# Will this change to a Trainium2 kernel pass its check?

The kernel runs 3 model parts in a row (persimmon, moonl, qwen317) on the 8 cores of one Trainium2 chip. It is written with Tile and Bass and kept as a source tree under src/, which a build step joins into one file. The check builds it, runs it in the instruction-level simulator with the race detector on, and compares the outputs with a reference. The source before the change passes.

## The change

~~~diff
--- a/src/common/attend.py
+++ b/src/common/attend.py
@@ -23,7 +23,7 @@
     def __init__(self, job, view):
         m = job.mem
         self.job, self.view = job, view
-        self.score_banks = Ring([m.banks[0:2], m.banks[2:4]])
+        self.score_pairs, self.score_banks = Ring([m.banks[0:2], m.banks[2:4]]), m.ring(*view.score_banks)
         self.flip_banks, self.mix_bank = m.ring(4, 5), m.banks[6]
         self.out_banks, self.late_banks = m.ring(7), m.ring(7, 0, 1, 2, 3)
         self.third_banks = m.ring(3)
@@ -59,8 +59,9 @@
             yield self.output(self.late_banks)
     def scores(self, u):
         job, pe = self.job, self.job.pe
-        banks = self.score_banks.next()
-        u.pair, u.banks = banks[0].pair, banks if u.keys > 512 else banks[:1]
+        u.banks = self.score_pairs.next() if u.keys > 512 else [self.score_banks.next()]
+        u.pair = u.banks[0].pair
+        u.s = u.pair[:, : u.keys] if u.keys > 512 else u.banks[0].f32[:, : u.keys]
         job.touch(u.pair, job.mem.table16, *self.view.operands[0])
         hold(pe, *(b.free for b in u.banks), *self.view.score_marks(u.tile))
         for start in range(0, u.keys, 512):
@@ -68,14 +69,14 @@
             terms = self.view.score_terms(u.head, u.tile, slice(start, stop))
             for j, (q, k) in enumerate(terms):
                 ends = stop < u.keys and j == len(terms) - 1
-                pe.matmul(u.pair[:, start:stop], q, k, start=j == 0, stop=ends)
-        u.scored = job.P.tick(pe.matmul(u.pair[:, u.keys - 128 : u.keys], job.ident, job.causal, start=False, stop=True))
+                pe.matmul(u.s[:, start:stop], q, k, start=j == 0, stop=ends)
+        u.scored = job.P.tick(pe.matmul(u.s[:, u.keys - 128 : u.keys], job.ident, job.causal, start=False, stop=True))
     def soften(self, u):
         job = self.job
         u.probs, room = self.probs.next(), self.rooms.next()
         top, u.total = room[:, 0:1], room[:, 1:2]
         job.touch(u.pair, self.room, u.probs.t)
-        u.p, s = u.probs.t[:, : u.keys], u.pair[:, : u.keys]
+        u.p, s = u.probs.t[:, : u.keys], u.s
         hold(job.dve, u.scored)
         maxed = job.V.tick(job.dve.tensor_reduce(top, s, AX.X, Op.max, negate=True))
         hold(job.act, maxed, u.probs.free)
--- a/src/moonl/attention.py
+++ b/src/moonl/attention.py
@@ -5,6 +5,7 @@
 class View:
     prefix, heads, chunks, chunks_a_step = "m_", HEADS, 3, 3
     dve_copies = maximum_last = True
+    score_banks = 0, 1, 2
     def __init__(self, job, marks):
         self.job, self.mem, self.marks = job, job.mem, marks
         m = job.mem
--- a/src/persimmon/attention.py
+++ b/src/persimmon/attention.py
@@ -3,6 +3,7 @@
 class View:
     prefix, heads, chunks, chunks_a_step = "p_", HEADS, 4, 1
     dve_copies = False
+    score_banks = 0, 2
     maximum_last = False
     def __init__(self, job):
         self.job, self.mem = job, job.mem
--- a/src/persimmon/middle.py
+++ b/src/persimmon/middle.py
@@ -8,7 +8,7 @@
 def blocks_of(ap, n):
     return ap[:, : BLOCKS * n].rearrange("p (k r) -> p k r", k=BLOCKS)
 def sum_columns(job, group, banks):
-    m, act, dve, tiles = job.mem, job.act, job.dve, GROUPS[group]
+    m, act, tiles = job.mem, job.act, GROUPS[group]
     half, first, width = tiles[0] // 3, RUN * (tiles[0] % 3), RUN * len(tiles) * BLOCKS
     rows, received, res = getattr(m, f"rows{half}"), [getattr(m, f"recv{t}") for t in tiles], getattr(m, f"resP{group}")
     job.touch(rows, res, m.sumsP)
@@ -20,22 +20,25 @@
     hold(act, full)
     for i, bank in enumerate(banks):
         cut = slice(share * i, share * i + share)
-        copied = job.A.tick(act.activation(m.sumsP[:, cut], bank.f32[:, :share], Act.Copy))
-    hold(dve, copied)
-    for i, bank in enumerate(banks):
-        bank.free = job.V.tick(dve.tensor_copy(flat[:, share * i : share * i + share], bank.f32[:, :share]))
-    return copied, bank.free
-def center(job, group, summed, bank):
-    m, act, dve, n, (copied, kept) = job.mem, job.act, job.dve, RUN * len(GROUPS[group]), summed
-    res, sums, centered = getattr(m, f"resP{group}"), blocks_of(m.sumsP, n), blocks_of(m.centeredP, n)
-    job.touch(res, m.sumsP, m.centeredP, m.squaresP, m.scaledP, m.vec_cols, bank.pair)
-    full = totals(job, lambda k: sums[:, k, :], BLOCKS, n, bank, copied)
-    hold(dve, full, kept)
-    mean = over_blocks(bank.f32[:, :n], BLOCKS)
-    bank.free = job.V.tick(dve.scalar_tensor_tensor(centered, mean, -1.0 / WIDTH, res[:], Op.mult, Op.add))
-    hold(act, bank.free)
+        act.activation(m.sumsP[:, cut], bank.f32[:, :share], Act.Copy)
+        bank.free = job.A.tick(act.activation(flat[:, cut], bank.f32[:, :share], Act.Copy))
+    return bank.free
+def mean(job, group, copied, bank):
+    m, n = job.mem, RUN * len(GROUPS[group])
+    sums = blocks_of(m.sumsP, n)
+    job.touch(m.sumsP, m.meansP)
+    hold(job.act, totals(job, lambda k: sums[:, k, :], BLOCKS, n, bank, copied))
+    bank.free = job.A.tick(job.act.activation(m.meansP[:, :n], bank.f32[:, :n], Act.Copy, scale=-1.0 / WIDTH))
+    return bank.free
+def center(job, group, totalled):
+    m, act, dve, n = job.mem, job.act, job.dve, RUN * len(GROUPS[group])
+    res, centered = getattr(m, f"resP{group}"), blocks_of(m.centeredP, n)
+    job.touch(res, m.centeredP, m.squaresP, m.scaledP, m.meansP, m.vec_cols)
+    hold(dve, totalled)
+    last = job.V.tick(dve.tensor_tensor(centered, res[:], over_blocks(m.meansP[:, :n], BLOCKS), Op.add))
+    hold(act, last)
     squared = job.A.tick(act.activation(m.squaresP[:, : BLOCKS * n], m.centeredP[:, : BLOCKS * n], Act.Square))
-    hold(dve, bank.free)
+    hold(dve, last)
     gain = over_rows(all_columns(job, "persimmon_g_m", BLOCKS), n)
     return squared, job.V.tick(dve.tensor_tensor(blocks_of(m.scaledP, n), centered, gain, Op.mult))
 def root(job, group, centered, bank):
--- a/src/persimmon/plan.py
+++ b/src/persimmon/plan.py
@@ -55,6 +55,7 @@
     for name, dtype, at in (("sums", BF16, 162816), ("squares", BF16, 164352), ("centered", F32, 165888), ("scaled", F32, 168960)):
         put(f"{name}P", (128, 768), dtype, at, (1, 4))
     put("rootsP", (128, 48), F32, 172032, (1, 4))
+    put("meansP", (128, 48), F32, 172224, (1, 4))
     for i in range(2):
         put(f"relu{i}", (128, 384), F32, 151552 + 1536 * i, (3, 4))
     attend.place(mem, "p_", 173056, (1, 2))
--- a/src/persimmon/program.py
+++ b/src/persimmon/program.py
@@ -57,12 +57,13 @@
         with job.section():
             summed = middle.sum_columns(job, group, [m.banks[5]])
             advance(steps, 1)
-            centered = middle.center(job, group, summed, m.banks[4])
+            totalled = middle.mean(job, group, summed, m.banks[4])
             advance(steps, 1)
-            rooted = middle.root(job, group, centered, m.banks[5])
+            centered = middle.center(job, group, totalled)
             advance(steps, 1)
+            rooted = middle.root(job, group, centered, m.banks[4])
+            rows = tile(t)
             normed = middle.norm(job, group, rooted)
-            rows = tile(t)
         x.scatter(received[t][:], rows[:])
         x.gather(getattr(m, f"gathered{group}")[:], normed[:])
     with job.section():
@@ -74,7 +75,7 @@
         up.blocks(0, range(0, 4))
         summed = middle.sum_columns(job, 2, m.banks[6:8])
         up.blocks(0, range(4, 5))
-        centered = middle.center(job, 2, summed, m.banks[4])
+        centered = middle.center(job, 2, middle.mean(job, 2, summed, m.banks[4]))
         up.blocks(0, range(5, 6))
         normed = middle.norm(job, 2, middle.root(job, 2, centered, m.banks[5]))
     x.gather(m.gathered2[:, :, :8], normed[:, :8])
~~~

## Review

The diff moves short score rows from bank pairs to a ring of single banks named by view.score_banks in src/common/attend.py. Which lines of that file take the other banks, free the score banks, and order a new score matmul against the readers of the previous one?

~~~text
$ cat -n src/common/attend.py | sed -n '1,80p'
1	from concourse import mybir
2	from src.common.arena import BF16, F32
3	from src.common.order import Ring, Slot, hold
4	Op, Act = mybir.AluOpType, mybir.ActivationFunctionType
5	AX = mybir.AxisListType
6	def place(mem, prefix, at, phases):
7	    for i in range(2):
8	        mem.place(f"{prefix}probs{i}", (128, 768), BF16, at + 1536 * i, phases)
9	        mem.place(f"{prefix}probsT{i}", (128, 768), BF16, at + 3072 + 1536 * i, phases)
10	        mem.place(f"{prefix}mixT{i}", (128, 256), BF16, at + 6144 + 512 * i, phases)
11	    mem.place(f"{prefix}soft_room", (128, 8), F32, at + 7168, phases)
12	def advance(steps, n):
13	    for _ in range(n):
14	        assert next(steps) is None
15	def finish(steps):
16	    while (done := next(steps)) is None:
17	        pass
18	    return done
19	class Unit:
20	    def __init__(self, tile, head):
21	        self.tile, self.head, self.keys = tile, head, 128 * (tile + 1)
22	class Attention:
23	    def __init__(self, job, view):
24	        m = job.mem
25	        self.job, self.view = job, view
26	        self.score_banks = Ring([m.banks[0:2], m.banks[2:4]])
27	        self.flip_banks, self.mix_bank = m.ring(4, 5), m.banks[6]
28	        self.out_banks, self.late_banks = m.ring(7), m.ring(7, 0, 1, 2, 3)
29	        self.third_banks = m.ring(3)
30	        pair = lambda name: Ring([Slot(getattr(m, f"{view.prefix}{name}{i}")) for i in range(2)])
31	        self.probs, self.flips, self.mixes = pair("probs"), pair("probsT"), pair("mixT")
32	        self.room = getattr(m, f"{view.prefix}soft_room")
33	        self.rooms = Ring([self.room[:, 2 * i : 2 * i + 2] for i in range(4)])
34	        self.chunks, self.copies = [], []
35	    def tiles(self, tiles, send):
36	        units = [Unit(t, h) for t in tiles for h in range(self.view.heads)]
37	        n = len(units)
38	        last = self.view.maximum_last
39	        for i in range(-2, n + 1):
40	            if i + 2 < n:
41	                self.scores(units[i + 2])
42	            if 0 <= i + 1 < n and not last:
43	                self.soften(units[i + 1])
44	            done = [self.output(self.out_banks)] if len(self.chunks) > 1 and self.view.chunks_a_step > 1 else []
45	            if 0 <= i < n:
46	                self.flip(units[i])
47	            if i >= 1:
48	                self.mix(units[i - 1])
49	            if 0 <= i + 1 < n and last:
50	                self.soften(units[i + 1])
51	            if self.chunks:
52	                done.append(self.output(self.out_banks))
53	            if self.chunks and self.view.chunks_a_step > 2:
54	                done.append(self.output(self.third_banks if i > 3 else self.out_banks))
55	            if i >= 1 and units[i - 1].head == self.view.heads - 1:
56	                self.collect(units[i - 1], send())
57	            yield done[-1] if done else None
58	        while self.chunks:
59	            yield self.output(self.late_banks)
60	    def scores(self, u):
61	        job, pe = self.job, self.job.pe
62	        banks = self.score_banks.next()
63	        u.pair, u.banks = banks[0].pair, banks if u.keys > 512 else banks[:1]
64	        job.touch(u.pair, job.mem.table16, *self.view.operands[0])
65	        hold(pe, *(b.free for b in u.banks), *self.view.score_marks(u.tile))
66	        for start in range(0, u.keys, 512):
67	            stop = min(start + 512, u.keys)
68	            terms = self.view.score_terms(u.head, u.tile, slice(start, stop))
69	            for j, (q, k) in enumerate(terms):
70	                ends = stop < u.keys and j == len(terms) - 1
71	                pe.matmul(u.pair[:, start:stop], q, k, start=j == 0, stop=ends)
72	        u.scored = job.P.tick(pe.matmul(u.pair[:, u.keys - 128 : u.keys], job.ident, job.causal, start=False, stop=True))
73	    def soften(self, u):
74	        job = self.job
75	        u.probs, room = self.probs.next(), self.rooms.next()
76	        top, u.total = room[:, 0:1], room[:, 1:2]
77	        job.touch(u.pair, self.room, u.probs.t)
78	        u.p, s = u.probs.t[:, : u.keys], u.pair[:, : u.keys]
79	        hold(job.dve, u.scored)
80	        maxed = job.V.tick(job.dve.tensor_reduce(top, s, AX.X, Op.max, negate=True))
~~~

Line 65 makes the tensor engine hold each taken bank's free tick before line 71 writes; line 54 also takes bank 3 for later outputs. From these lines: where is a score bank's free tick set after line 80, relative to the next score at line 41, and how do flip, mix and output guard their banks?

~~~text
$ cat -n src/common/attend.py | sed -n '80,150p'
80	        maxed = job.V.tick(job.dve.tensor_reduce(top, s, AX.X, Op.max, negate=True))
81	        hold(job.act, maxed, u.probs.free)
82	        u.exped = job.A.tick(job.act.activation(u.p, s, Act.Exp, bias=top, accum_out=u.total))
83	        for bank in u.banks:
84	            bank.free = u.exped
85	    def flip(self, u):
86	        job, dve, pe = self.job, self.job.dve, self.job.pe
87	        hold(dve, u.exped)
88	        inverted = job.V.tick(dve.reciprocal(u.total, u.total))
89	        hold(dve, inverted)
90	        ready = job.V.tick(dve.tensor_scalar(u.p, u.p, u.total, None, Op.mult))
91	        u.bank = self.flip_banks.next()
92	        job.touch(u.bank.pair, self.room, u.probs.t, job.mem.table16)
93	        hold(pe, ready, u.bank.free)
94	        for k in range(u.tile + 1):
95	            cut = slice(128 * k, 128 * k + 128)
96	            last = pe.transpose(u.bank.b16[:, cut], u.p[:, cut], job.ident)
97	        u.probs.free = u.turned = job.P.tick(last)
98	    def mix(self, u):
99	        job, pe, view = self.job, self.job.pe, self.view
100	        u.flips = self.flips.next()
101	        job.touch(u.flips.t, self.mix_bank.pair, u.bank.pair, *view.operands[1])
102	        hold(job.dve, u.turned, u.flips.free)
103	        u.bank.free = job.V.tick(job.dve.tensor_copy(u.flips.t[:, : u.keys], u.bank.b16[:, : u.keys]))
104	        hold(pe, u.bank.free, *view.value_marks(u.tile))
105	        if u.head == 0:
106	            hold(pe, self.mix_bank.free)
107	        rows, cols = view.mix_place(u.head)
108	        for k in range(u.tile + 1):
109	            flipped = u.flips.t[:, 128 * k : 128 * k + 128]
110	            last = pe.matmul(self.mix_bank.f32[rows, cols], view.values(u.head, k), flipped, start=k == 0, stop=k == u.tile)
111	        u.flips.free = u.mixed = job.P.tick(last)
112	    def collect(self, u, out):
113	        job, slot = self.job, self.mixes.next()
114	        job.touch(slot.t, self.mix_bank.pair)
115	        hold(job.act, u.mixed, slot.free)
116	        self.mix_bank.free = job.A.tick(job.act.activation(slot.t[:], self.mix_bank.f32[:, :256], Act.Copy))
117	        self.chunks = [(u.tile, slot, self.mix_bank.free, out, n) for n in range(self.view.chunks)]
118	    def output(self, banks):
119	        job, pe, view = self.job, self.job.pe, self.view
120	        tile, slot, mixed, out, n = self.chunks.pop(0)
121	        bank, cut = banks.next(), slice(512 * n, 512 * n + 512)
122	        job.touch(bank.pair, slot.t, out, *view.operands[2])
123	        hold(pe, mixed, bank.free, *view.out_marks)
124	        for k in range(2):
125	            last = pe.matmul(bank.f32, slot.t[:, 128 * k : 128 * k + 128], view.out_weights(k, cut), start=k == 0, stop=k == 1)
126	        slot.free = self.read = job.P.tick(last)
127	        if (banks is self.late_banks or view.dve_copies) and n % 2:
128	            hold(job.dve, slot.free)
129	            bank.free = job.V.tick(job.dve.tensor_copy(out[:, cut], bank.f32))
130	        else:
131	            hold(job.act, slot.free)
132	            bank.free = job.A.tick(job.act.activation(out[:, cut], bank.f32, Act.Copy))
133	        self.copies.append(bank.free)
134	        if n == view.chunks - 1:
135	            copies, self.copies = self.copies, []
136	            return tile, out, copies
~~~

Lines 83-84 free the score bank in soften, which line 43 or 50 runs after line 41 has issued the next score, so two consecutive units need disjoint banks, also where the keys cross 512. From view.heads, the Attention class and its tiles method: what are HEADS and the tile orders for each view?

~~~text
$ grep -rnE 'HEADS|Attention\(|\.tiles\(|score_banks|attention\.|attend\.|third_banks' src
src/ending.py:67:        attend.turn(job, flip_bank)
src/ending.py:74:        scored = attend.scores(job, m.banks[5])
src/ending.py:75:        softened = attend.soften(job, m.banks[5], scored)
src/ending.py:76:        divided = attend.divide(job, softened)
src/ending.py:79:        attend.flip_weights(job, flip_bank, divided)
src/ending.py:82:        mixed = attend.values(job, m.banks[5])
src/handover.py:18:                attention.silence_copy(job)
src/handover.py:65:    steps = attention.begin(job, projection.marks).tiles(ORDER, job.send_rows)
src/moonl/config.py:2:HEADS, PLAIN, TURNED, VALUE = 2, 128, 64, 128
src/moonl/project.py:4:from src.moonl.config import BLOCKS, HALVES, HEADS, LATENT_BLOCKS, PLAIN, SCALE, TILES, TURNED
src/moonl/project.py:27:    for h in range(HEADS):
src/moonl/project.py:62:        for h in range(HEADS):
src/moonl/project.py:78:        for h in range(HEADS):
src/moonl/project.py:105:        for h in range(HEADS):
src/moonl/project.py:111:        values = m.wlift[:].rearrange("p k (h e) -> p k h e", h=HEADS)
src/moonl/plan.py:43:    attend.place(mem, "m_", 173056, (8, 8))
src/moonl/attention.py:4:from src.moonl.config import HEADS, VALUE
src/moonl/attention.py:6:    prefix, heads, chunks, chunks_a_step = "m_", HEADS, 3, 3
src/moonl/attention.py:36:    return Attention(job, View(job, marks))
src/common/attend.py:26:        self.score_banks = Ring([m.banks[0:2], m.banks[2:4]])
src/common/attend.py:29:        self.third_banks = m.ring(3)
src/common/attend.py:54:                done.append(self.output(self.third_banks if i > 3 else self.out_banks))
src/common/attend.py:62:        banks = self.score_banks.next()
src/persimmon/config.py:2:HEADS, HEAD, TURN = 4, 64, 16
src/persimmon/config.py:3:COLS = HEADS * HEAD
src/persimmon/plan.py:60:    attend.place(mem, "p_", 173056, (1, 2))
src/persimmon/attention.py:2:from src.persimmon.config import HEAD, HEADS
src/persimmon/attention.py:4:    prefix, heads, chunks, chunks_a_step = "p_", HEADS, 4, 1
src/persimmon/attention.py:25:    return Attention(job, View(job))
src/persimmon/program.py:18:        steps = attention.begin(job).tiles(range(6), job.send_rows)
~~~

Moonl has two heads and runs tiles(ORDER) from src/handover.py:65; Persimmon has four heads over range(6), line 18 of its program. Those lines did not show the value of ORDER, which fixes the sequence of the ring 0, 1, 2 against the pairs. Where is ORDER set, and what does it hold?

~~~text
$ grep -rnE '\bORDER\b' src
src/handover.py:3:from src.moonl.config import ORDER
src/handover.py:65:    steps = attention.begin(job, projection.marks).tiles(ORDER, job.send_rows)
src/moonl/config.py:6:ORDER = (0, 1, 4, 3, 2)
src/moonl/program.py:3:from src.moonl.config import ORDER, WIDTH
src/moonl/program.py:12:    for t in ORDER[:3]:
src/moonl/program.py:20:    scatter(ORDER[3], rows)
src/moonl/program.py:26:    scatter(ORDER[4], rows)
~~~

ORDER is 0, 1, 4, 3, 2, so with two heads the fourth short unit (tile 1, head 1) takes bank 0 again from ring 0, 1, 2, and the first 640-key unit takes banks 0 and 1. What do Ring, hold and tick do: is any wait added beyond those handed in?

~~~text
$ cat -n src/common/order.py | sed -n '1,80p'
1	from typing import NamedTuple
2	class Mark(NamedTuple):
3	    sem: object
4	    n: int
5	class Clock:
6	    def __init__(self, tc, name):
7	        self.sem, self.n = tc.alloc_semaphore(name), 0
8	    def tick(self, inst):
9	        inst.then_inc(self.sem, 1)
10	        self.n += 1
11	        return Mark(self.sem, self.n)
12	    def last(self):
13	        return Mark(self.sem, self.n)
14	class Known:
15	    counts = {}
16	    @classmethod
17	    def nothing(cls):
18	        cls.counts = {}
19	def hold(engine, *marks):
20	    latest = {}
21	    for m in marks:
22	        if m is not None and m.n > Known.counts.get((id(engine), id(m.sem)), 0):
23	            if id(m.sem) not in latest or m.n > latest[id(m.sem)].n:
24	                latest[id(m.sem)] = m
25	    for key, m in latest.items():
26	        Known.counts[id(engine), key] = m.n
27	        engine.wait_ge(m.sem, m.n)
28	class Ring:
29	    def __init__(self, items):
30	        self.items, self.k = list(items), 0
31	    def next(self):
32	        self.k += 1
33	        return self.items[(self.k - 1) % len(self.items)]
34	class Slot:
35	    def __init__(self, t):
36	        self.t, self.free = t, None
~~~

Lines 64 and 77 of src/common/attend.py pass u.pair to job.touch, and lines 63 and 71 use banks by pair; whether that adds an order is still to be seen. Where are touch, section, the bank pairs and ring defined in src/?

~~~text
$ grep -rnE 'def (touch|section|ring|send_rows|place)|banks =|\.pair =|class (Bank|Job|Mem|Arena)|tile_critical|no_sync|skip_' src
src/handover.py:76:        projection.banks, projection.swap_banks = m.ring(0, 1, 7), m.ring(4)
src/qwen317/plan.py:9:def place(mem):
src/moonl/config.py:14:def places(tiles):
src/moonl/mlp.py:9:        self.job, self.banks = job, m.ring(0, 1, 2, 3)
src/moonl/mlp.py:18:            slot, fulls, banks = self.silus.next(), [], [self.banks.next() for _ in range(2)]
src/moonl/project.py:34:        self.job, self.banks, self.swap_banks = job, m.ring(0, 1, 2, 3), m.ring(4, 5)
src/moonl/plan.py:17:def place(mem):
src/common/arena.py:7:class Bank:
src/common/arena.py:9:        self.pair = pair
src/common/arena.py:13:class Arena:
src/common/arena.py:18:        self.banks = [Bank(self.pairs[i // 2], i % 2) for i in range(8)]
src/common/arena.py:19:    def place(self, name, shape, dtype, at, phases):
src/common/arena.py:34:    def ring(self, *numbers):
src/common/job.py:6:class Job:
src/common/job.py:25:    def section(self):
src/common/job.py:27:        with self.tc.tile_critical(done=self.done):
src/common/job.py:33:    def send_rows(self):
src/common/job.py:36:    def touch(self, *tensors):
src/common/attend.py:6:def place(mem, prefix, at, phases):
src/common/attend.py:26:        self.score_banks = Ring([m.banks[0:2], m.banks[2:4]])
src/common/attend.py:28:        self.out_banks, self.late_banks = m.ring(7), m.ring(7, 0, 1, 2, 3)
src/common/attend.py:29:        self.third_banks = m.ring(3)
src/common/attend.py:62:        banks = self.score_banks.next()
src/common/attend.py:63:        u.pair, u.banks = banks[0].pair, banks if u.keys > 512 else banks[:1]
src/persimmon/mlp.py:9:        self.job, self.banks = job, m.ring(0, 1, 2, 3)
src/persimmon/mlp.py:45:        banks = [self.take(group) for _ in which]
src/persimmon/plan.py:11:def place(mem):
src/build.py:181:    def place(name):
~~~

Marks are plain tick counts, hold adds only the marks handed in, and touch and section lie in src/common/job.py. Moonl's attention is stepped from src/handover.py, whose line 76 sets a projection ring on banks 0, 1, 7. What stands on the engines around the first steps there?

~~~text
$ cat -n src/handover.py | sed -n '40,98p'
40	        job.touch(out)
41	    x.gather(m.latent0[:], lat[:])
42	    with job.section():
43	        squared = enter_half(job, 1)
44	        rest, lowered = mlp.down(job, 5, out, banks, (), range(3, 4))
45	        job.result([out], [*copies, *rest])
46	    x.scatter(m.recv5[:], out[:])
47	    with job.section():
48	        own, normed = enter.norm(job, 1, squared, m.banks[5])
49	    x.gather(m.tokens1[:], own[:])
50	    with job.section():
51	        project.turn_tables(job, m.banks[4], [lowered])
52	        projection.arrange(0)
53	        ready = enter.latent(job, 1, own, normed, m.banks[6])
54	        qwen317_plan.load_keys(job, range(2), [job.P.last()])
55	        asked = projection.queries(0)
56	        job.result([m.tokens0], [asked])
57	        lat = enter.flip_latent(job, 1, ready, m.banks[7])
58	    x.gather(m.latent1[:], lat[:])
59	    return projection
60	def down_and_entry(job):
61	    m, x, banks, pages = job.mem, job.exchange, job.mem.ring(0, 1, 2, 3), tail.pages(job)
62	    job.xT_marks, job.normed_mark, job.latn_read = [None, None], None, None
63	    job.kcache_marks = [None] * 4
64	    projection = second_half(job, banks, *first_half(job, banks))
65	    steps = attention.begin(job, projection.marks).tiles(ORDER, job.send_rows)
66	    with job.section():
67	        projection.keys_values(0)
68	        advance(steps, 2)
69	        last = tail.columns_out(job, (5,), m.banks[4])
70	        tail.rows_out(job, 0, job.xT_marks[0], [m.banks[5], m.banks[7]])
71	        job.rows1_marks = tail.rows_out(job, 1, last, [m.banks[6], m.banks[4]])
72	    for i in (0, 2, 4):
73	        x.to_first(pages[i : i + 2], i)
74	    with job.section():
75	        advance(steps, 2)
76	        projection.banks, projection.swap_banks = m.ring(0, 1, 7), m.ring(4)
77	        projection.arrange(1)
78	        asked = projection.queries(1)
79	        job.result([m.tokens1], [asked])
80	        projection.keys_values(1)
81	        qwen317_plan.load_small(job, [asked])
82	    with job.tc.If(job.rank < 1):
83	        x.store_own(job.outs[0], pages, range(6))
84	        x.store_others(job.outs[0], pages, range(6))
85	    return steps
~~~

Line 75 takes the steps with index 0 and 1, so the fourth unit is scored there and softened only in the next step, while line 76 gives banks 0, 1, 7 to the projection of lines 78-80. Do touch and section in the job file order accesses within or between sections?

~~~text
$ cat -n src/common/job.py | sed -n '1,60p'
1	from contextlib import contextmanager
2	from src.common.arena import Arena
3	from src.common.exchange import Exchange
4	from src.common.order import Clock, Known, hold
5	from src.common.stream import Stream
6	class Job:
7	    def __init__(self, tc, ins, outs):
8	        Known.nothing()
9	        self.tc, self.nc, self.ins, self.outs = tc, tc.nc, ins, outs
10	        nc = tc.nc
11	        self.pe, self.dve, self.act, self.pool, self.sp = nc.tensor, nc.vector, nc.scalar, nc.gpsimd, nc.sync
12	        self.P, self.V, self.A, self.G = (Clock(tc, f"{n}_count") for n in ("pe", "dve", "act", "pool"))
13	        self.mem = Arena(nc)
14	        self.early, self.late = tc.alloc_semaphore("section_open"), tc.alloc_semaphore("section_result")
15	        self.stream = Stream(self, depth=12)
16	        self.exchange = Exchange(self)
17	        self.rank_on_act, self._rank = self.act.partition_id(), None
18	        self.done, self.results, self.sends = None, [], 0
19	    @property
20	    def rank(self):
21	        if self._rank is None:
22	            self._rank = self.sp.partition_id()
23	        return self._rank
24	    @contextmanager
25	    def section(self):
26	        self.done, self.results = {(self.early, 1): [], (self.late, 1): []}, []
27	        with self.tc.tile_critical(done=self.done):
28	            self.pe.nop().then_inc(self.early, 1)
29	            yield
30	            hold(self.pool, *self.results)
31	            self.pool.nop().then_inc(self.late, 1)
32	        self.done = None
33	    def send_rows(self):
34	        self.sends = self.sends % 3 + 1
35	        return getattr(self.mem, f"send{self.sends - 1}")
36	    def touch(self, *tensors):
37	        listed = self.done[self.early, 1]
38	        for t in tensors:
39	            if all(t.name != x.name for x in listed):
40	                listed.append(t[:])
41	    def result(self, tensors, marks):
42	        self.done[self.late, 1] += [t[:] for t in tensors]
43	        self.results += marks
~~~

Inside a section touch adds no wait, and section adds a hold of the pool engine for the results at its end (line 30), none between scores and soften: touch lists tensors for the early mark of a nop at the section's head. Thus, inside a section, the kernel's own order between scores and soften comes from hold. Moonl's program names ORDER in lines 12-26: does it take the step with index 2 inside one section, and with which banks beside it?

~~~text
$ cat -n src/moonl/program.py | sed -n '1,55p'
1	from src.common.attend import advance, finish
2	from src.moonl import middle
3	from src.moonl.config import ORDER, WIDTH
4	def attention_and_middle(job, steps):
5	    m, x = job.mem, job.exchange
6	    def scatter(t, rows):
7	        x.scatter(getattr(m, f"recv{t}")[:, :WIDTH], rows[:, :WIDTH])
8	    def traced():
9	        _, rows, copies = finish(steps)
10	        job.result([rows], copies)
11	        return rows
12	    for t in ORDER[:3]:
13	        with job.section():
14	            rows = traced()
15	        scatter(t, rows)
16	    with job.section():
17	        advance(steps, 1)
18	        summed = middle.sum_columns(job, 0, m.banks[0])
19	        rows = traced()
20	    scatter(ORDER[3], rows)
21	    with job.section():
22	        own = middle.norm(job, middle.root(job, summed, m.banks[4]))
23	    x.gather(m.group0[:], own[:])
24	    with job.section():
25	        rows = traced()
26	    scatter(ORDER[4], rows)
27	    assert next(steps, None) is None
~~~

Moonl's program resumes the steps at line 14 in a section that calls finish and then job.result, so the step with index 2 runs there. Besides that, the Persimmon hunks move root to bank 4 for groups 0 and 1 and move rows = tile(t) earlier. In src/persimmon/program.py, how do advance counts place bank 4 against the flip ring 4, 5?

~~~text
$ cat -n src/persimmon/program.py | sed -n '10,85p'
10	            job.result([done[1]], done[2])
11	            waiting.append(done[:2])
12	    with x.block([m.first1[:]], sends=1):
13	        with job.section():
14	            first = Opening(job)
15	        x.gather(m.first1[:], m.firstT1[:])
16	    with job.section():
17	        first.projections(vectors)
18	        steps = attention.begin(job).tiles(range(6), job.send_rows)
19	        advance(steps, 2)
20	        for t in (3, 4, 5):
21	            for i in range(4):
22	                first.quarter(t, i)
23	                step()
24	                if i == 0:
25	                    first.flip(t - 2, 7)
26	                    first.measure(t - 1)
27	                if i == 1:
28	                    first.finish(t - 1)
29	            first.begin(t)
30	        step()
31	        keep(job, job.mem.banks[5], 3)
32	        first.flip(4, 7)
33	        first.measure(5)
34	        step()
35	        keep(job, job.mem.banks[4], 3)
36	        step()
37	        keep(job, job.mem.banks[5], 3)
38	        first.finish(5)
39	        step()
40	        keep(job, job.mem.banks[4], 3)
41	        first.flip(5, 7)
42	        first.close()
43	    return first.own, steps, waiting
44	def attention_and_up(job, own, steps, waiting, begun, raised):
45	    m, x, job.own_marks = job.mem, job.exchange, own
46	    received = m.numbered("recv", range(6))
47	    def tile(t):
48	        _, rows, copies = finish(steps)
49	        job.result([rows], copies)
50	        return rows
51	    for t, rows in waiting:
52	        x.scatter(received[t][:], rows[:])
53	    with job.section():
54	        rows = tile(2)
55	    x.scatter(received[2][:], rows[:])
56	    for group, t in ((0, 3), (1, 4)):
57	        with job.section():
58	            summed = middle.sum_columns(job, group, [m.banks[5]])
59	            advance(steps, 1)
60	            centered = middle.center(job, group, summed, m.banks[4])
61	            advance(steps, 1)
62	            rooted = middle.root(job, group, centered, m.banks[5])
63	            advance(steps, 1)
64	            normed = middle.norm(job, group, rooted)
65	            rows = tile(t)
66	        x.scatter(received[t][:], rows[:])
67	        x.gather(getattr(m, f"gathered{group}")[:], normed[:])
68	    with job.section():
69	        rows = tile(5)
70	    x.scatter(received[5][:], rows[:])
71	    assert next(steps, None) is None
72	    up = mlp.Up(job)
73	    with job.section():
74	        up.blocks(0, range(0, 4))
75	        summed = middle.sum_columns(job, 2, m.banks[6:8])
76	        up.blocks(0, range(4, 5))
77	        centered = middle.center(job, 2, summed, m.banks[4])
78	        up.blocks(0, range(5, 6))
79	        normed = middle.norm(job, 2, middle.root(job, 2, centered, m.banks[5]))
80	    x.gather(m.gathered2[:, :, :8], normed[:, :8])
81	    x.gather(m.gathered2[:, :, 8:], normed[:, 8:])
82	    with job.section():
83	        up.blocks(0, range(6, 8))
84	        up.blocks(1, range(8))
85	        keep(job, m.banks[7], 8)
~~~

In the Persimmon program, sum_columns, center and root take banks 5, 4, 5 around two advances of one step; the diff puts root on bank 4 after a third. The heavier question stays Moonl's bank 0: which lines of src/moonl/project.py take projection.banks and set the free marks for queries and keys_values?

~~~text
$ grep -rnE 'banks|def |hold\(|matmul|\.free' src/moonl/project.py
6:def widen_angles(job):
9:    hold(pool, *job.angle2_marks)
15:def turn_tables(job, bank, after):
19:        hold(pe, job.widened, bank.free)
22:        hold(act, job.P.tick(last), *after)
24:        bank.free = job.turn2_ready = job.A.tick(act.activation(table[:], src, Act.Copy, scale=SCALE))
26:    hold(job.pool, *after, job.G.last())
30:        hold(job.pool, job.qr_cleared)
32:    def __init__(self, job):
34:        self.job, self.banks, self.swap_banks = job, m.ring(0, 1, 2, 3), m.ring(4, 5)
37:    def columns(self, half, weights, blocks, source):
39:        bank = self.banks.next()
41:        hold(pe, bank.free)
43:            last = pe.matmul(bank.f32[:, :width], weights(k), source(k), start=k == 0, stop=k == blocks - 1)
45:    def note(self, name, half, mark):
48:    def queries(self, half):
56:        hold(pe, *job.wq2_marks)
59:        hold(act, full, self.turned)
61:        bank.free = copied = job.A.tick(act.activation(dst, by_core(bank.f32[:, :width]), Act.Copy))
64:            hold(act, full)
66:            bank.free = job.A.tick(act.activation(dst, by_core(bank.f32[:, :width]), Act.Copy, scale=SCALE))
67:            self.note("qn", half, bank.free)
68:        swapped = self.swap_banks.next()
70:        hold(pe, copied, swapped.free)
71:        done = job.P.tick(pe.matmul(swapped.f32[:, :width], swap(job), raw, start=True, stop=True))
73:        hold(dve, copied, job.turn2_ready)
75:        hold(dve, done)
76:        swapped.free = V.tick(dve.tensor_tensor(m.qx[:, :width], swapped.f32[:, :width], flat(m.turn2_1), Op.mult))
77:        hold(dve, swapped.free)
84:    def arrange(self, half):
99:    def keys_values(self, half):
103:        hold(pe, job.wlift_mark, *self.moved)
107:            hold(act, full)
109:            bank.free = job.A.tick(act.activation(dst, bank.f32[:, :width], Act.Copy))
110:            self.note("kn", half, bank.free)
113:            bank = self.banks.next()
115:            hold(pe, bank.free)
117:                last = pe.matmul(bank.f32[:, :256], m.latp[:, k, t, :], values[:, k, :, PLAIN:], start=k == 0, stop=k == LATENT_BLOCKS - 1)
119:            hold(dve, full)
120:            bank.free = self.marks["v"][t] = job.V.tick(dve.tensor_copy(m.v2[:, t, :], bank.f32[:, :256]))
~~~

Line 43 of src/moonl/project.py writes projection banks after the hold of bank.free at line 41, and lines 61, 66 free them in queries; bank 0 is thus handed out over an unsoftened score. The last open question is how the detector treats such pairs: do the documents say that unordered PSUM accesses by two engines are reported?

~~~text
$ grep -rnE '[Rr]ace|vector clock|happens.before' docs
(library or docs, not printed)
~~~

The printed part of the documents did not show how the detector treats PSUM pairs, so that point rests on the wait lines alone. Persimmon's meansP placement and its middle stages were not opened and stay open. What does the check report for the changed kernel, given Moonl's bank 0 handed out again before soften has read it?

## Verdict

1. The change gives units of at most 512 keys a separate ring of banks; longer units keep the alternating pairs. Before, one ring of pairs kept consecutive units on disjoint banks.
2. In src/common/attend.py, line 41 scores unit i+2 before line 50 softens unit i+1; lines 83-84 set bank.free in soften. A score for unit i+2 therefore sees an older free mark on the bank of unit i+1.
3. Moonl has two heads and ORDER = (0, 1, 4, 3, 2). Units 0 to 3 take banks 0, 1, 2, 0 of its ring. Unit 4 has 128 * 5 = 640 keys and takes the first pair, banks 0 and 1.
4. At i = 2, unit 4's matmuls write bank 0 while unit 3's scores there await soften. soften holds u.scored of unit 3, an earlier tensor-engine tick. In flip and mix the vector engine waits for u.exped and u.turned, likewise from before unit 4's matmuls. Line 127 adds nothing, since chunks are still empty. touch and section add no wait between them.
5. Earlier, src/handover.py:76-80 also gives bank 0 to the projection while unit 3 is unsoftened; project.py:41 holds only bank.free. That alone likely spoils values.
6. Persimmon's ring 0, 2 with 16 short units ends on bank 2 before pair 0, 1: closed. meansP's neighbours and the middle's waits were not read: open, weighed lower.
7. The unordered write and read of bank 0 weigh most: a data race.

Forecast: data race.

## The check

~~~text
tile_stack_persimmon_moonl_qwen317.py: 44 modules, 2395 lines
E   concourse.bass_interp.WorkerRaceCondition: Worker process crashed during simulation: 1 (exit code 1), 2 (exit code 1), 3 (exit code 1), 4 (exit code 1), 5 (exit code 1), 6 (exit code 1), 7 (exit code 1), 8 (exit code 1)
E   Worker 1 raised bass_rust.PsumBankConflict: PSUM bank conflict (core 0): DVE READ(pair0) and the earlier PE WRITE(pair0) both use PSUM bank 0, partitions 0-31, and nothing orders them: the earlier instruction is PE instruction #1718 and engine DVE is only synchronized with PE instructions through #1716. Two engines may not access one 2048-byte PSUM bank within the same 32-partition quadrant at the same time, reads included and whether or not their bytes overlap (here partitions 0-127 on PE and 0-127 on DVE): the bank is one single-ported RAM per partition and the hardware does not arbitrate. On trn2 the NEFF runs to completion and NRT reports TRAINIUM_NC_ERROR_TYPE_PSUM_COLLISION (NRT_EXEC_COMPLETED_WITH_ERR, code 1004), a colliding read can return corrupted data and a colliding Activation or DVE write is mostly dropped; measured for every pairing of a PE write, an Activation read or write and a DVE read or write in one block, clean across quadrants and across banks. Order the two with a semaphore wait, or put them on different banks. (neuron-cc's scheduler fences such pairs, in 
E   Prior Instruction I-4372 :  PE Matmult out=[dt.float32@pair0_set:[[1024, 128], [1, 512]]] in=[dt.bfloat16@timed_kernel/krT_193_set:[[640, 128], [1, 512]], dt.bfloat16@timed_kernel/qrz_231_set+512:[[1280, 128], [1, 128]]] start_tensor_calc=False stop_tensor_calc=True tile_size=(128, 128) tile_position=(0, 0)  layer=timed_kernel
E   Current Instruction I-4385 : DVE TensorReduce out=[dt.float32@timed_kernel/m_soft_room_217_set+6:[[8, 128], [1, 1]]] in=[dt.float32@pair0_set:[[1024, 128], [1, 256]]] op=AluOpType.max axis=AxisListType.X negate=True  update:S[dve_count]++1 layer=timed_kernel
E   Prior WRITE AP: PhysicalAccessPattern(ap=[[1024, 128], [1, 512]], offset=0, dtype=dt.float32, dynamic_ap_info=None, memref='pair0', memsetref='pair0_set', shape_register=None, bass_ap=None)
E   Current READ AP: PhysicalAccessPattern(ap=[[1024, 128], [1, 256]], offset=0, dtype=dt.float32, dynamic_ap_info=None, memref='pair0', memsetref='pair0_set', shape_register=None, bass_ap=None)
E   Prior Instruction Traceback:
E     File "test_sim_stack_persimmon_moonl_qwen317.py", line 1161, in test_tile_stack_persimmon_moonl_qwen317
E       _rtest()
E     File "test_sim_stack_persimmon_moonl_qwen317.py", line 867, in test_tile_stack_persimmon_moonl_qwen317
E       _ret = tile_stack_persimmon_moonl_qwen317_kernel(tc, ins, outs)
E     File "src/main.py:9, in tile_stack_persimmon_moonl_qwen317_kernel
E       schedule__run(common_job__Job(tc, ins, outs))
E     File "src/schedule.py:27, in schedule__run
E       moonl_program__attention_and_middle(job, steps)
E     File "src/moonl/program.py:14, in moonl_program__attention_and_middle
E       rows = traced()
E     File "src/moonl/program.py:9, in traced
E       _, rows, copies = common_attend__finish(steps)
E     File "src/common/attend.py:16, in common_attend__finish
E       while (done := next(steps)) is None:
E     File "src/common/attend.py:41, in tiles
E       self.scores(units[i + 2])
E     File "src/common/attend.py:72, in scores
E       pe.matmul(u.s[:, start:stop], q, k, start=j == 0, stop=ends)
E   Current Instruction Traceback:
E     File "test_sim_stack_persimmon_moonl_qwen317.py", line 1161, in test_tile_stack_persimmon_moonl_qwen317
E       _rtest()
E     File "test_sim_stack_persimmon_moonl_qwen317.py", line 867, in test_tile_stack_persimmon_moonl_qwen317
E       _ret = tile_stack_persimmon_moonl_qwen317_kernel(tc, ins, outs)
E     File "src/main.py:9, in tile_stack_persimmon_moonl_qwen317_kernel
E       schedule__run(common_job__Job(tc, ins, outs))
E     File "src/schedule.py:27, in schedule__run
E       moonl_program__attention_and_middle(job, steps)
E     File "src/moonl/program.py:14, in moonl_program__attention_and_middle
E       rows = traced()
E     File "src/moonl/program.py:9, in traced
E       _, rows, copies = common_attend__finish(steps)
E     File "src/common/attend.py:16, in common_attend__finish
E       while (done := next(steps)) is None:
...
E       self.soften(units[i + 1])
E     File "src/common/attend.py:81, in soften
E       maxed = job.V.tick(job.dve.tensor_reduce(top, s, common_attend__AX.X, common_attend__Op.max, negate=True))
E   (The other workers' errors are in this exception's `raised`, and on stderr.)
1 failed
~~~

## Finding the cause

The check reports a PSUM conflict on bank 0 between unit 4's score matmul and unit 3's reduce, as traced. A new ring order must keep unit 3 off banks 0, 1, 4 and 7. Which lines under src/ take a bank by number and so restrict the choice for Moonl?

~~~text
$ grep -rnE '\bbanks\[[0-9]|ring\([0-9]' src
src/ending.py:9:    banks, flip_bank = m.ring(0, 1, 2, 3), m.banks[4]
src/ending.py:24:        summed = middle.sum_columns(job, 1, m.banks[6])
src/ending.py:26:        rooted = middle.root(job, summed, m.banks[4])
src/ending.py:27:        middle.token_residual(job, m.ring(5, 6, 7))
src/ending.py:38:        summed = middle.sum_columns(job, 2, m.banks[6])
src/ending.py:43:        rooted = middle.root(job, summed, m.banks[7])
src/ending.py:60:        enter.columns(job, m.recv5, m.banks[6])
src/ending.py:63:        enter.measure(job, m.banks[7])
src/ending.py:64:        project.project(job, m.banks[5])
src/ending.py:68:        early = [tail.columns_out(job, g, m.banks[6 + g]) for g in range(2)]
src/ending.py:74:        scored = attend.scores(job, m.banks[5])
src/ending.py:75:        softened = attend.soften(job, m.banks[5], scored)
src/ending.py:82:        mixed = attend.values(job, m.banks[5])
src/ending.py:83:        sent = tail.columns_out(job, 2, m.banks[6])
src/ending.py:89:        sent = tail.columns_out(job, 3, m.banks[7])
src/ending.py:92:        used = finish.tokens(job, m.recv5, m.ring(4, 5, 6, 7))
src/ending.py:93:        rows.turn(0, m.banks[0:2])
src/ending.py:94:        rows.turn(1, m.banks[2:4])
src/ending.py:99:            rows.turn(g, m.banks[2 * g - 4 : 2 * g - 2])
src/handover.py:8:    marks = [tail.columns_out(job, tiles, m.banks[6 + i]) for i, tiles in enumerate((((0, 1), (2,)), ((3, 4),))[half])]
src/handover.py:29:        own, normed = enter.norm(job, 0, squared, m.banks[5])
src/handover.py:37:        ready = enter.latent(job, 0, own, normed, m.banks[6])
src/handover.py:39:        lat = enter.flip_latent(job, 0, ready, m.banks[7])
src/handover.py:48:        own, normed = enter.norm(job, 1, squared, m.banks[5])
src/handover.py:51:        project.turn_tables(job, m.banks[4], [lowered])
src/handover.py:53:        ready = enter.latent(job, 1, own, normed, m.banks[6])
src/handover.py:57:        lat = enter.flip_latent(job, 1, ready, m.banks[7])
src/handover.py:61:    m, x, banks, pages = job.mem, job.exchange, job.mem.ring(0, 1, 2, 3), tail.pages(job)
src/handover.py:69:        last = tail.columns_out(job, (5,), m.banks[4])
src/handover.py:70:        tail.rows_out(job, 0, job.xT_marks[0], [m.banks[5], m.banks[7]])
src/handover.py:71:        job.rows1_marks = tail.rows_out(job, 1, last, [m.banks[6], m.banks[4]])
src/handover.py:76:        projection.banks, projection.swap_banks = m.ring(0, 1, 7), m.ring(4)
src/moonl/mlp.py:9:        self.job, self.banks = job, m.ring(0, 1, 2, 3)
src/moonl/mlp.py:27:            banks[0].free = job.A.tick(act.activation(slot.t[:, :width], banks[0].f32[:, :width], Act.Silu))
src/moonl/mlp.py:28:            hold(dve, fulls[1], banks[0].free)
src/moonl/mlp.py:32:            up = banks[1].f32[:, :width].rearrange("p (r t i) -> p r t i", **order)
src/moonl/mlp.py:33:            banks[1].free = slot.free = job.V.tick(dve.tensor_tensor(out, gate, up, Op.mult))
src/moonl/project.py:34:        self.job, self.banks, self.swap_banks = job, m.ring(0, 1, 2, 3), m.ring(4, 5)
src/moonl/program.py:18:        summed = middle.sum_columns(job, 0, m.banks[0])
src/moonl/program.py:22:        own = middle.norm(job, middle.root(job, summed, m.banks[4]))
(70 lines in all)
~~~

The listed lines let handover.py:76 keep banks 0, 1, 7 and 4 for the projection and program.py:18 use bank 0 after one step past the third tile. The ring 2, 1, 0 gives unit 3 bank 2, unit 6 bank 1 and unit 9 bank 1, so unit 3 is off the projection's banks and unit 9 is off bank 0. Does that order end the bank 0 conflict and the whole check with a pass?

The message names PSUM bank 0: the vector engine's TensorReduce of a 256-key unit (attend.soften) is unordered after the tensor engine's 512-column matmul into pair0 (attend.scores). The line score_banks = 0, 1, 2 in src/moonl/attention.py sets it off. With ORDER = (0, 1, 4, 3, 2) and two heads, units 0 to 3 take banks 0, 1, 2, 0. Unit 4 has 640 keys and takes pair 0, 1, while unit 3 on bank 0 is softened only later in the same step; bank.free of bank 0 then does not yet cover unit 3's readers. The projection of src/handover.py:76-80 also writes banks 0 and 1 while unit 3 is unsoftened. Unit 3 must lie on bank 2 of these three, which the order 2, 1, 0 gives.

~~~diff
--- a/src/moonl/attention.py
+++ b/src/moonl/attention.py
@@ -5,7 +5,7 @@
 class View:
     prefix, heads, chunks, chunks_a_step = "m_", HEADS, 3, 3
     dve_copies = maximum_last = True
-    score_banks = 0, 1, 2
+    score_banks = 2, 1, 0
     def __init__(self, job, marks):
         self.job, self.mem, self.marks = job, job.mem, marks
         m = job.mem
~~~

The conflict on bank 0 should go, since unit 3 lies on bank 2, unit 4 on banks 0 and 1, unit 5 on 2 and 3, and unit 6 on bank 1. The check likely passes; the unread Persimmon middle stages are the remaining doubt for values.

~~~text
tile_stack_persimmon_moonl_qwen317.py: 44 modules, 2395 lines
Relative error of output 0 in the simulator: 3.547e-03
Relative error of output 1 in the simulator: 4.986e-03
Relative error of output 2 in the simulator: 5.137e-03
1 passed
~~~

## Why

In src/common/attend.py before the change, line 41 scores unit i+2 before line 50 softens unit i+1, and soften sets bank.free at lines 83-84. Moonl's ring 0, 1, 2 put unit 3 on bank 0, and unit 4, with 640 keys, took banks 0 and 1. Bank 0's free mark did not yet cover unit 3's readers, and soften held unit 3's earlier u.scored, so the check reported unit 4's matmul and the later TensorReduce on pair0 as unordered. The ring 2, 1, 0 put unit 3 on bank 2, and the check passed. This also took unit 3 off the projection's banks, so the runs do not isolate that overlap.

To carry away: in these runs, Moonl's scores held where units 3 and 4 lay on disjoint banks, and failed where they shared bank 0.

Read before the verdict: src/common/attend.py:1-80, src/common/attend.py:80-150, src/common/order.py:1-80, src/handover.py:40-98, src/common/job.py:1-60, src/moonl/program.py:1-55, src/persimmon/program.py:10-85.
